# Will this change to a Trainium2 kernel pass its check?

The kernel runs 3 model parts in a row (sdxl, openelm, qwen317) on the 8 cores of one Trainium2 chip. It is written with Tile and Bass and kept as a source tree under src/, which a build step joins into one file. The check builds it, runs it in the instruction-level simulator with the race detector on, and compares the outputs with a reference. The source before the change passes.

## The change

~~~diff
--- a/src/sdxl/oproj.py
+++ b/src/sdxl/oproj.py
@@ -9,11 +9,11 @@
 def row_banks(k):
     return [k.bank("row", [P, 320])[:] for _ in range(2)]
 def own_rows_table(k):
-    table = np.zeros((64, 2, P), np.float32)
-    for j, b, i in np.ndindex(2, 2, 32):
-        table[32 * j + i, b, 64 * j + 32 * b + i] = 1
-    table = k.nc.inline_tensor(table.reshape(64, 2 * P), name="s_own_rows_table")
-    k.nc.gpsimd.dma_start(out=k.tile("s_own_rows")[0:64, :, :].rearrange("p b q -> p (b q)"), in_=table[:, :])
+    table = np.zeros((P, 2, 2, P), np.float32)
+    for j, c, b, i in np.ndindex(2, 2, 2, 32):
+        table[32 * (2 * j + c) + i, b, c, 64 * j + 32 * b + i] = 1
+    table = k.nc.inline_tensor(table.reshape(P, 4 * P), name="s_own_rows_table")
+    k.nc.gpsimd.dma_start(out=k.tile("s_own_rows")[:].rearrange("p b c q -> p (b c q)"), in_=table[:, :])
 def begin(k):
     outs, x = row_banks(k), k.tile("s_xown")
     own = lambda n, j: x[0:64, j * cfg.SPLIT : (j + 1) * cfg.SPLIT]
@@ -22,7 +22,7 @@
 def self_out(k, outs):
     nc, got, place, x1 = k.nc, k.tile("s_op_all"), k.tile("s_own_rows"), k.tile("s_x1")
     for c, out in enumerate(outs):
-        chain(nc, out, ((place[0:64, r % 2, :], got[0:64, r, c * 320 : (c + 1) * 320]) for r in range(8)), first=False)
+        chain(nc, out, ((place[:, r % 2, c, :], got[:, r, :]) for r in range(8)), first=False)
     h2, h2T = k.tile("s_h2"), k.tile("s_h2T")
     layer_norm_pair(k, halves(h2), outs, cfg.EPS, "s_ln2", lambda: warm(k, 3), lambda: warm(k, 6))
     for out, ps in zip(halves(x1), outs):
--- a/src/sdxl/plan.py
+++ b/src/sdxl/plan.py
@@ -46,9 +46,9 @@
     region("s_rec", [10], F32, "s_attn", "s_attn"),
     region("s_mix", [2, 320], BF16, "s_attn", "s_attn"),
     region("s_mixT", [2, 3, 128], BF16, "s_attn", "s_attn"),
-    region("s_op", [2, 2, 640], BF16, "s_attn", "s_oproj"),
-    region("s_op_all", [8, 640], BF16, "start", "s_oproj"),
-    region("s_own_rows", [2, 128], BF16, "start", "s_oproj"),
+    region("s_op", [4, 2, 320], BF16, "s_attn", "s_oproj"),
+    region("s_op_all", [8, 320], BF16, "start", "s_oproj"),
+    region("s_own_rows", [2, 2, 128], BF16, "start", "s_oproj"),
     region("s_memT", [16, 128], BF16, "s_attn", "s_ckv"),
     region("s_ckv", [2, 160], BF16, "s_ckv", "s_cq"),
     region("s_ckv_all", [8, 2, 160], BF16, "start", "s_cattn"),
--- a/src/sdxl/selfattn.py
+++ b/src/sdxl/selfattn.py
@@ -44,7 +44,7 @@
     for c in range(4):
         out = k.bank("mm", [P, 320])
         chain(k.nc, out[:], ((mT[:, kt, :], w[:, kt, c * 320 : (c + 1) * 320]) for kt in range(3)))
-        k.copy("av"[c % 2], op[:, c // 2, par, c % 2 * 320 : c % 2 * 320 + 320], out[:])
+        k.copy("av"[c % 2], op[:, c, par, :], out[:])
 def attend(k):
     ckv.prepare(k)
     vectors.turn(k)
@@ -54,7 +54,7 @@
     for n in range(len(PAIRS) + 2):
         if n < len(PAIRS):
             scores(k, n)
-            warm(k, (5, 3, 1, 0, 0)[n])
+            warm(k, (5, 3, 2, 1, 1)[n])
         if 0 <= n - 1 < len(PAIRS):
             turn(k, 2 * n - 2)
             turn(k, 2 * n - 1)
@@ -67,5 +67,5 @@
             partial(k, 0)
     partial(k, 1)
     src = k.tile("s_op")[:].rearrange("p j r c -> p (j r) c")
-    k.exchange.scatter("s_op_all", src, "R (S q) a c -> S (a q) R c", dst=k.tile("s_op_all")[0:64, :, :], hold="sent")
+    k.exchange.scatter("s_op_all", src, "R (S q) a c -> S (a q) R c", hold="sent")
 
~~~

## Review

The diff moves s_op_all and s_own_rows from rows 0:64 to the whole tile, reshapes s_op and drops dst from the scatter. Which lines of src name these tiles, the scatter and the hold argument?

~~~text
$ grep -rnE 's_op\b|s_op_all|s_own_rows|scatter|hold\b|def warm|warm\(' src
src/sdxl/selfattn.py:39:    mix, mT, op, w = k.tile("s_mix"), k.tile("s_mixT")[:, par], k.tile("s_op"), k.tile("s_wo")
src/sdxl/selfattn.py:57:            warm(k, (5, 3, 1, 0, 0)[n])
src/sdxl/selfattn.py:69:    src = k.tile("s_op")[:].rearrange("p j r c -> p (j r) c")
src/sdxl/selfattn.py:70:    k.exchange.scatter("s_op_all", src, "R (S q) a c -> S (a q) R c", dst=k.tile("s_op_all")[0:64, :, :], hold="sent")
src/sdxl/ckv.py:18:    k.exchange.gather("s_ckv_all", own[:].rearrange("p t c -> p (t c)"), "R p c -> S p R c", dst=k.tile("s_ckv_all")[:].rearrange("p r t c -> p r (t c)"), hold="sent")
src/sdxl/crossattn.py:45:    warm(k, 7)
src/sdxl/crossattn.py:50:    warm(k, 3)
src/sdxl/plan.py:49:    region("s_op", [2, 2, 640], BF16, "s_attn", "s_oproj"),
src/sdxl/plan.py:50:    region("s_op_all", [8, 640], BF16, "start", "s_oproj"),
src/sdxl/plan.py:51:    region("s_own_rows", [2, 128], BF16, "start", "s_oproj"),
src/sdxl/ffn.py:15:    layer_norm_pair(k, halves(h3), halves(x2), cfg.EPS, "s_ln3", lambda: warm(k, 3), lambda: warm(k, 6))
src/sdxl/ffn.py:24:        k.exchange.gather(f"s_h3T_all{par}", own[:].rearrange("p k n -> p (k n)"), "R p c -> S p R c", hold="arrived" if par == 1 else None)
src/sdxl/ffn.py:44:    k.exchange.scatter(f"s_part_all{par}", part[:].rearrange("p j h c -> p (j h) c"), "R (S q) a c -> S (a q) R c", hold="arrived" if par == 1 else None)
src/sdxl/oproj.py:15:    table = k.nc.inline_tensor(table.reshape(64, 2 * P), name="s_own_rows_table")
src/sdxl/oproj.py:16:    k.nc.gpsimd.dma_start(out=k.tile("s_own_rows")[0:64, :, :].rearrange("p b q -> p (b q)"), in_=table[:, :])
src/sdxl/oproj.py:23:    nc, got, place, x1 = k.nc, k.tile("s_op_all"), k.tile("s_own_rows"), k.tile("s_x1")
src/sdxl/oproj.py:27:    layer_norm_pair(k, halves(h2), outs, cfg.EPS, "s_ln2", lambda: warm(k, 3), lambda: warm(k, 6))
src/qwen317/inputs.py:26:    k.exchange.gather("q_hT_all", hT[:].rearrange("p n q -> p (n q)"), "R p c -> S p R c", hold="arrived")
src/qwen317/ffn.py:18:    k.exchange.scatter("q_part_all", src, "R (S q) j c -> S (j q) R c")
src/schedule.py:41:    k.exchange.open(["s_kv_peer", "s_op_all", "s_ckv_all"], held=3)
src/schedule.py:52:    warm(k, 16)
src/schedule.py:66:    warm(k, 8)
src/schedule.py:82:    warm(k, 12)
src/schedule.py:88:    warm(k, 8)
src/schedule.py:107:    warm(k, 14)
src/schedule.py:130:    warm(k, 18)
src/common/order.py:17:def warm(k, count, cols=512):
src/common/exchange.py:21:    def _broadcast(self, name, src, dst, hold=None, **form):
src/common/exchange.py:22:        dst, local = self.k.tile(name)[:] if dst is None else dst, self.local.pop() if hold else None
src/common/exchange.py:24:        self._wait(name, inc, local, self.k.nc.gpsimd.remote_dma_broadcast_local_sem_inc, src, dst, hold)
src/common/exchange.py:25:    def _wait(self, name, inc, local, local_inc, src, dst, hold):
src/common/exchange.py:26:        if hold:
src/common/exchange.py:28:        self.cc.wait_inc(self.sems[name], inc, acquire=[dst], block_collective=hold == "arrived")
src/common/exchange.py:29:    def gather(self, name, src, pattern, dst=None, hold=None):
src/common/exchange.py:30:        return self._broadcast(name, src, dst, hold, repeat=pattern)
src/common/exchange.py:31:    def scatter(self, name, src, pattern, dst=None, hold=None):
src/common/exchange.py:32:        return self._broadcast(name, src, dst, hold, rearrange=pattern)
src/openelm/attn.py:52:    k.exchange.gather("o_h2T_all", hT[:].rearrange("p m c -> p (m c)"), "R p c -> S p R c", hold="arrived")
src/openelm/ffn.py:26:    k.exchange.scatter(f"o_part_all{half}", part[:], "R (S q) j c -> S (j q) R c", dst=k.tile(f"o_part_all{half}")[0:64, :, :], hold="arrived" if half == 0 else None)
src/openelm/qkv.py:33:    k.exchange.gather("o_kvT_all", kvT[:, 0:96], "R p c -> S p R c", hold="arrived")
~~~

The grep placed the scatter in selfattn.py line 70 and the warm count in line 57. What order of engines, banks and tiles does selfattn.py use around partial and attend?

~~~text
$ cat -n src/sdxl/selfattn.py | sed -n '1,75p'
1	from src.common import vectors
2	from src.common.core import ACT, ALU, BF16, P, X
3	from src.common.linear import chain
4	from src.common.order import warm
5	from src.sdxl import ckv
6	from src.sdxl import config as cfg
7	from src.sdxl.qkv import keys, values
8	PAIRS = [((0, 0), (0, 1)), ((0, 2), (0, 3)), ((0, 4), (1, 4)), ((1, 0), (1, 1)), ((1, 2), (1, 3))]
9	LAST = {2: 0, 4: 1}
10	def scores(k, n):
11	    nc, banks = k.nc, [k.bank("mm", [P, 512]) for _ in range(2)]
12	    for half, kv in enumerate(("s_kv", "s_kv_peer")):
13	        for s, (par, h) in zip(banks, PAIRS[n]):
14	            m, rows = h // 2, slice(h % 2 * 64, h % 2 * 64 + 64)
15	            q = k.tile("s_QT")[rows, m, par:256:2]
16	            nc.tensor.matmul(s[:, half * 256 : half * 256 + 256], q, keys(k.tile(kv))[rows, m, :], start=True, stop=True)
17	    for i, s in enumerate(banks):
18	        u = 2 * n + i
19	        nmax = k.tile("s_nmax")[:, u : u + 1]
20	        nc.vector.tensor_reduce(out=nmax, in_=s[:], axis=X, op=ALU.max, negate=True)
21	        nc.scalar.activation(k.tile(f"s_P{u % 4}")[:], s[:], ACT.Exp, bias=nmax, scale=1.0)
22	def turn(k, u):
23	    p, pT, ps = k.tile(f"s_P{u % 4}"), k.tile(f"s_PT{u % 4}"), k.bank("tr", [P, 4, P], BF16)
24	    for kt in range(4):
25	        k.nc.tensor.transpose(ps[:, kt, :], p[:, kt * P : (kt + 1) * P], k.ident[:])
26	    k.copy("va"[u % 2], pT[:], ps[:])
27	def mix(k, u, outs):
28	    par, h = PAIRS[u // 2][u % 2]
29	    pT = k.tile(f"s_PT{u % 4}")
30	    for kt in range(4):
31	        V = values(k.tile("s_kv" if kt < 2 else "s_kv_peer"))
32	        k.nc.tensor.matmul(outs[par][:, h, :], pT[:, kt, :], V[:, kt % 2, h, :], start=kt == 0, stop=kt == 3)
33	def finish(k, par, outs):
34	    r = k.tile("s_rec")[:, par * 5 : par * 5 + 5]
35	    out = k.tile("s_mix")[:, par, :].rearrange("p (h e) -> p h e", e=64)
36	    k.nc.vector.reciprocal(r, outs[par][:, :, 64])
37	    k.nc.vector.tensor_mul(out, outs[par][:, :, 0:64], r.unsqueeze(2).to_broadcast([P, 5, 64]))
38	def partial(k, par):
39	    mix, mT, op, w = k.tile("s_mix"), k.tile("s_mixT")[:, par], k.tile("s_op"), k.tile("s_wo")
40	    ps = k.bank("tr", [P, 3, P], BF16)
41	    for kt, at in enumerate((0, 128, 192)):
42	        k.nc.tensor.transpose(ps[:, kt, :], mix[:, par, at : at + P], k.ident[:])
43	    k.nc.vector.tensor_copy(mT, ps[:])
44	    for c in range(4):
45	        out = k.bank("mm", [P, 320])
46	        chain(k.nc, out[:], ((mT[:, kt, :], w[:, kt, c * 320 : (c + 1) * 320]) for kt in range(3)))
47	        k.copy("av"[c % 2], op[:, c // 2, par, c % 2 * 320 : c % 2 * 320 + 320], out[:])
48	def attend(k):
49	    ckv.prepare(k)
50	    vectors.turn(k)
51	    for load in k.later:
52	        load()
53	    outs = [k.bank("acc", [P, 5, 65]) for _ in range(2)]
54	    for n in range(len(PAIRS) + 2):
55	        if n < len(PAIRS):
56	            scores(k, n)
57	            warm(k, (5, 3, 1, 0, 0)[n])
58	        if 0 <= n - 1 < len(PAIRS):
59	            turn(k, 2 * n - 2)
60	            turn(k, 2 * n - 1)
61	        if n >= 2:
62	            mix(k, 2 * n - 4, outs)
63	            mix(k, 2 * n - 3, outs)
64	            if n - 2 in LAST:
65	                finish(k, LAST[n - 2], outs)
66	        if n == len(PAIRS):
67	            partial(k, 0)
68	    partial(k, 1)
69	    src = k.tile("s_op")[:].rearrange("p j r c -> p (j r) c")
70	    k.exchange.scatter("s_op_all", src, "R (S q) a c -> S (a q) R c", dst=k.tile("s_op_all")[0:64, :, :], hold="sent")
~~~

The grep showed schedule.py line 41 opening the exchange with held=3 and several warm counts. In what order does schedule.py run the phases?

~~~text
$ cat -n src/schedule.py | sed -n '1,80p'
1	from src.common import consts, vectors
2	from src.common.arena import Arena
3	from src.common.core import Core
4	from src.common.exchange import Exchange
5	from src.common.order import Filler, warm
6	from src.common.pipeline import Sems
7	from src.common.stages import AT
8	from src.common.stream import Stream
9	from src.openelm import attn as o_attn
10	from src.openelm import ffn as o_ffn
11	from src.openelm import inputs as o_inputs
12	from src.openelm import load as o_load
13	from src.openelm import plan as o_plan
14	from src.openelm import qkv as o_qkv
15	from src.qwen317 import ffn as q_ffn
16	from src.qwen317 import inputs as q_inputs
17	from src.qwen317 import load as q_load
18	from src.qwen317 import plan as q_plan
19	from src.sdxl import ckv, crossattn, ffn, ln1, load, oproj, qkv, selfattn
20	from src.sdxl import config as cfg
21	from src.sdxl.plan import REGIONS
22	LOADS = [
23	    "s_wk", "s_wv", "s_wq", "s_mem", "s_wckv", "s_wo",
24	    *[f"s_w{n}{j}" for n in ("cq", "co", "gate", "up", "down") for j in range(2)],
25	    "o_wq0", "o_wq1", "o_wkv", "o_wo0", "o_wo1", *[f"o_w{n}{c}" for n in ("gate", "up", "down") for c in range(2)],
26	    *[f"q_wgate{j}" for j in range(6)], *[f"q_wup{j}" for j in range(6)], "q_wdown0", "q_wdown1",
27	]
28	LAST = ["s_y_all0", "o_y_all0", "o_y_all1", "q_y_all"]
29	def at(k, stage):
30	    k.arena.now = AT[stage]
31	    k.stream.pump()
32	def resume(k, stage):
33	    k.stream.gate(k.exchange.sent)
34	    at(k, stage)
35	def sdxl(k):
36	    k.pid, k.pool_pid = k.nc.sync.partition_id(), k.nc.gpsimd.partition_id()
37	    load.x_tiles(k)
38	    load.columns(k)
39	    consts.early(k, cfg.EPS)
40	    qkv.prepare(k)
41	    k.exchange.open(["s_kv_peer", "s_op_all", "s_ckv_all"], held=3)
42	    o_load.halves(k)
43	    oproj.own_rows_table(k)
44	    small = vectors.load(k) + load.own_rows(k) + consts.late(k) + q_load.row_weights(k)
45	    k.later = o_load.rope_inputs(k) + o_load.mask_inputs(k) + o_load.gains(k)
46	    k.nc.gpsimd.tensor_copy(k.tile("s_cols32")[:], k.tile("s_cols")[:])
47	    k.stream.pump(until="s_wq")
48	    k.stream.small = small
49	    k.arena.set_banks(tr=(0, 1, 6, 7), warm=(5,))
50	    at(k, "s_ln1")
51	    k.stream.flush()
52	    warm(k, 16)
53	    ln1.run(k)
54	    at(k, "s_qkv")
55	    k.arena.set_banks(tr=(0, 1), mm=(2, 3, 4, 5), acc=(6, 7), stat=(7,), row=(2, 3, 4, 5), wide_row=(2, 4), warm=(6,))
56	    qkv.run(k)
57	    k.arena.now = AT["s_attn"]
58	    load.pad(k)
59	    resume(k, "s_attn")
60	    selfattn.attend(k)
61	    k.arena.now = AT["s_ckv"]
62	    ckv.project(k)
63	    x1 = oproj.begin(k)
64	    o_load.rope(k)
65	    o_load.mask(k)
66	    warm(k, 8)
67	    resume(k, "s_oproj")
68	    oproj.self_out(k, x1)
69	    k.exchange.open(["s_h3T_all1", "s_h3T_all0", "s_part_all1"], held=2)
70	    at(k, "s_cq")
71	    ffn.prepare(k)
72	    crossattn.queries(k)
73	    at(k, "s_cattn")
74	    crossattn.attend(k)
75	    at(k, "s_co")
76	    oproj.cross_out(k)
77	    at(k, "s_ln3")
78	    ffn.norm_and_gather(k)
79	    resume(k, "s_ffn1")
80	    k.arena.set_banks(tr=(0, 1), mm=(4, 5, 2, 3), wide=(6,), stat=(7,), warm=(7,))
~~~

The grep placed warm in order.py line 17. What do warm and its neighbours in order.py write, and on which engine?

~~~text
$ cat -n src/common/order.py | sed -n '1,60p'
1	from concourse import mybir
2	from src.common.core import P
3	class Filler:
4	    def __init__(self):
5	        self.queue = []
6	    def add(self, work):
7	        self.queue.append(work)
8	    def take(self, units):
9	        while units > 0 and self.queue:
10	            try:
11	                next(self.queue[0])
12	                units -= 1
13	            except StopIteration:
14	                self.queue.pop(0)
15	    def drain(self):
16	        self.take(10**6)
17	def warm(k, count, cols=512):
18	    ps = k.bank("warm", [P, 512])
19	    for _ in range(count):
20	        k.nc.tensor.matmul(ps[:, 0:cols], k.ident[:], k.zeros[:, 0:cols], start=True, stop=True)
21	def after(tc, later, earlier, reason):
22	    info = mybir.DependencyInfo(mybir.DependencyClass.Sync, mybir.DependencyReason.DATA)
23	    tc.add_manual_dep(later, earlier.name, info, reason=reason)
~~~

Schedule.py line 55 puts acc in banks 6 and 7 and warm in bank 6, and selfattn.py line 57 now issues warm after mix has begun at n equal to 2. Where are bank and set_banks defined?

~~~text
$ grep -rnE 'def bank|set_banks|def tile\b|def copy|banks\b|class Arena|class Region' src
src/sdxl/selfattn.py:11:    nc, banks = k.nc, [k.bank("mm", [P, 512]) for _ in range(2)]
src/sdxl/selfattn.py:13:        for s, (par, h) in zip(banks, PAIRS[n]):
src/sdxl/selfattn.py:17:    for i, s in enumerate(banks):
src/sdxl/crossattn.py:6:from src.sdxl.oproj import ORDER, row_banks
src/sdxl/crossattn.py:8:    nc, h2T, qc, outs = k.nc, k.tile("s_h2T"), k.tile("s_qc"), row_banks(k)
src/sdxl/ffn.py:36:def critical(k, par, banks):
src/sdxl/ffn.py:38:    pipeline.hidden(k, banks, tiles(f"s_h3T_all{par}", "s_wgate0", "s_wgate1", "s_wup0", "s_wup1"), *hidden(k, par))
src/sdxl/ffn.py:40:        pipeline.down(k, banks, tiles(f"s_hid{par}", "s_wdown0", "s_wdown1"), k.tile(f"s_part{par}"), *down(k, par, half))
src/sdxl/ffn.py:65:def background(k, par, banks):
src/sdxl/ffn.py:66:    yield from mlp.hidden(k, banks, *hidden(k, par))
src/sdxl/ffn.py:68:        yield from mlp.down(k, banks, *down(k, par, half))
src/sdxl/oproj.py:9:def row_banks(k):
src/sdxl/oproj.py:18:    outs, x = row_banks(k), k.tile("s_xown")
src/sdxl/oproj.py:36:    mT, outs = k.tile("s_mixcT"), row_banks(k)
src/schedule.py:49:    k.arena.set_banks(tr=(0, 1, 6, 7), warm=(5,))
src/schedule.py:55:    k.arena.set_banks(tr=(0, 1), mm=(2, 3, 4, 5), acc=(6, 7), stat=(7,), row=(2, 3, 4, 5), wide_row=(2, 4), warm=(6,))
src/schedule.py:80:    k.arena.set_banks(tr=(0, 1), mm=(4, 5, 2, 3), wide=(6,), stat=(7,), warm=(7,))
src/schedule.py:85:    k.arena.set_banks(tr=(0, 1), mm=(2, 3, 6), bg=(4, 5), wide=(6, 3), acc=(7,), stat=(7,), warm=(7,))
src/schedule.py:127:    k.arena.set_banks(tr=(0, 1), mm=(2, 3, 6, 7), bg=(4, 5), wide=(0, 1), warm=(4,))
src/schedule.py:141:    with tc.sbuf_pool(name="arena", bufs=1) as sbuf, tc.psum_pool(name="banks", bufs=1) as psum, tc.manual_schedule():
src/common/arena.py:7:class Region:
src/common/arena.py:39:class Arena:
src/common/arena.py:42:        self.banks, self.turn = {}, {}
src/common/arena.py:46:    def tile(self, name):
src/common/arena.py:49:    def set_banks(self, **groups):
src/common/arena.py:50:        self.banks, self.turn = groups, dict.fromkeys(groups, 0)
src/common/arena.py:51:    def bank(self, group, shape, dtype=mybir.dt.float32):
src/common/arena.py:52:        choice = self.banks[group]
src/common/core.py:12:    def tile(self, name):
src/common/core.py:17:    def bank(self, group, shape, dtype=F32):
src/common/core.py:19:    def copy(self, engine, out, in_):
src/common/mlp.py:3:def hidden(k, banks, hid, tokens, kts, rhs, weight, mts, act, acts, bias=None):
src/common/mlp.py:6:        gate, kw = k.bank(banks, [P, tokens]), {}
src/common/mlp.py:13:        up = k.bank(banks, [P, tokens])
src/common/mlp.py:20:def down(k, banks, outs, lhs, rhs, mts, cols, engines="av"):
src/common/mlp.py:22:        ps = k.bank(banks, [P, cols])
src/common/consts.py:12:def copy(k, out, in_, engine=None):
src/common/pipeline.py:6:def hidden(k, banks, reads, hid, tokens, kts, rhs, weight, mts, act, acts, bias=None):
src/common/pipeline.py:7:    nc, sems, n_mt, depth = k.nc, k.sems, len(mts), len(k.arena.banks[banks])
src/common/pipeline.py:8:    ps = [k.bank(banks, [P, tokens]) for _ in range(depth)]
(54 lines in all)
~~~

Schedule.py line 55 and selfattn.py lines 53 to 63 raise the question of bank 6. How does arena.py place a bank or a region?

~~~text
$ cat -n src/common/arena.py | sed -n '1,80p'
1	from concourse import mybir
2	from src.common.stages import ORDER
3	SBUF_BYTES = 191 * 1024
4	BANKS = 8
5	BANK_BYTES = 2048
6	SIZES = {mybir.dt.float32: 4, mybir.dt.bfloat16: 2}
7	class Region:
8	    def __init__(self, name, shape, dtype, first, last, load=None):
9	        self.name, self.shape, self.dtype, self.first, self.last, self.offset = name, shape, dtype, first, last, None
10	        self.load = first if load is None else load
11	        size = SIZES[dtype]
12	        for n in shape[1:]:
13	            size *= n
14	        self.bytes = -(-size // 32) * 32
15	    def meets(self, other):
16	        return self.first <= other.last and other.first <= self.last
17	WEIGHTS = [(1, 1), (1, 0.5), (0.5, 0.5), (2, 1), (1, 2), (0, 1), (1, 0), (0.25, 0.5), (0.5, 1)]
18	def pack(regions, capacity=SBUF_BYTES):
19	    for n, (a, b) in enumerate(WEIGHTS):
20	        try:
21	            return place(sorted(regions, key=lambda r: -(r.bytes**a) * (r.last - r.first + 1) ** b), capacity)
22	        except MemoryError as e:
23	            if n == len(WEIGHTS) - 1:
24	                raise e
25	def place(regions, capacity):
26	    placed = []
27	    for r in regions:
28	        busy = sorted((o.offset, o.offset + o.bytes) for o in placed if o.meets(r))
29	        at = 0
30	        for lo, hi in busy:
31	            if at + r.bytes <= lo:
32	                break
33	            at = max(at, hi)
34	        if at + r.bytes > capacity:
35	            raise MemoryError(f"no room for {r.name} ({r.bytes} bytes, stages {r.first} to {r.last}) at {at}")
36	        r.offset = at
37	        placed.append(r)
38	    return {r.name: r for r in regions}
39	class Arena:
40	    def __init__(self, sbuf, psum, regions):
41	        self.sbuf, self.psum, self.regions, self.now, self.serial = sbuf, psum, pack(regions), 0, 0
42	        self.banks, self.turn = {}, {}
43	    def check(self, name):
44	        r = self.regions[name]
45	        assert r.first <= self.now <= r.last, f"{name} is planned for {ORDER[r.first]} to {ORDER[r.last]}, not {ORDER[self.now]}"
46	    def tile(self, name):
47	        r = self.regions[name]
48	        return self.sbuf.tile(list(r.shape), r.dtype, name=name, offset=r.offset)
49	    def set_banks(self, **groups):
50	        self.banks, self.turn = groups, dict.fromkeys(groups, 0)
51	    def bank(self, group, shape, dtype=mybir.dt.float32):
52	        choice = self.banks[group]
53	        first = choice[self.turn[group] % len(choice)]
54	        self.turn[group] += 1
55	        self.serial += 1
56	        return self.psum.tile(list(shape), dtype, name=f"{group}_{self.serial}", offset=first * BANK_BYTES)
~~~

Arena.py line 56 takes each bank tile at a PSUM offset given by its bank number, and schedule.py line 55 lists bank 6 for both acc and warm. Which pages of docs describe tiles that overlap, releases, or explicit offsets under a manual schedule?

~~~text
$ grep -rnE 'overlap|manual_schedule|release|deadlock|offset=' docs
(library or docs, not printed)
~~~

In docs the grep pointed to 02-tile.md lines 29 to 54 on hand-placed tiles. When does a tile's write to shared bytes wait?

~~~text
$ cat -n docs/trainium-docs/programming-models/02-tile.md | sed -n '25,100p'
(library or docs, not printed)
~~~

The Tile page says of SBUF and PSUM tiles placed with offset= that the first write to one waits until every tile that was written before it and shares its bytes has been used for the last time. Schedule.py line 141 opens manual_schedule. Which docs page describes whether it keeps program order on each engine?

~~~text
$ grep -rnE '[Mm]anual.schedul|program order|order of the code|Deadlock detected' docs/trainium-docs/programming-models
(library or docs, not printed)
~~~

In docs the grep pointed to 02-tile.md lines 182 to 206. What does manual_schedule do when a later instruction must free the bytes?

~~~text
$ cat -n docs/trainium-docs/programming-models/02-tile.md | sed -n '180,215p'
(library or docs, not printed)
~~~

Schedule.py line 55 resets the bank turns before qkv.run, load.pad, the stream, vectors.turn and ckv.prepare. Do any of the bank calls in src take acc before selfattn.py line 53?

~~~text
$ grep -rnE '\.bank\(' src
src/sdxl/selfattn.py:11:    nc, banks = k.nc, [k.bank("mm", [P, 512]) for _ in range(2)]
src/sdxl/selfattn.py:23:    p, pT, ps = k.tile(f"s_P{u % 4}"), k.tile(f"s_PT{u % 4}"), k.bank("tr", [P, 4, P], BF16)
src/sdxl/selfattn.py:40:    ps = k.bank("tr", [P, 3, P], BF16)
src/sdxl/selfattn.py:45:        out = k.bank("mm", [P, 320])
src/sdxl/selfattn.py:53:    outs = [k.bank("acc", [P, 5, 65]) for _ in range(2)]
src/sdxl/ckv.py:7:        ps = k.bank("tr", [P, 4, P], BF16)
src/sdxl/ckv.py:14:    ps = k.bank("mm", [P, 2, cfg.CK])
src/sdxl/ckv.py:28:    ps, lo = k.bank("tr", [P, 5, P], BF16), 5 * half
src/sdxl/crossattn.py:18:    view = k.bank("wide_row", [P, 2, 512])[:].rearrange("p a (m q) -> p (a m) q", q=P)
src/sdxl/crossattn.py:28:    nc, pc, pcT, tr = k.nc, k.tile("s_Pc"), k.tile("s_PcT"), k.bank("tr", [P, 5, P], BF16)
src/sdxl/crossattn.py:33:    nc, pcT, V, ps = k.nc, k.tile("s_PcT"), k.tile("s_Vc"), k.bank("acc", [P, 5, 65])
src/sdxl/ffn.py:46:    ps, x2, row = k.bank(group, [P, cfg.QUARTER]), k.tile("s_x2"), bias_row(k, "sdxl_b_down")
src/sdxl/qkv.py:16:        ps = k.bank("mm", [P, 256])
src/sdxl/qkv.py:24:        ps = k.bank("mm", [P, cfg.GROUP_COLS])
src/sdxl/ln1.py:17:        ps = k.bank("tr", [P, 256], BF16)
src/sdxl/oproj.py:10:    return [k.bank("row", [P, 320])[:] for _ in range(2)]
src/qwen317/ffn.py:21:    ps = k.bank("wide", [P, cfg.PIECE])
src/common/core.py:18:        return self.arena.bank(group, shape, dtype)
src/common/mlp.py:6:        gate, kw = k.bank(banks, [P, tokens]), {}
src/common/mlp.py:13:        up = k.bank(banks, [P, tokens])
src/common/mlp.py:22:        ps = k.bank(banks, [P, cols])
src/common/order.py:18:    ps = k.bank("warm", [P, 512])
src/common/rows.py:20:    ps = k.bank("tr", [P, len(columns), P], BF16)
src/common/vectors.py:16:    ps = k.bank("tr", [P, ROWS], BF16)
src/common/pipeline.py:8:    ps = [k.bank(banks, [P, tokens]) for _ in range(depth)]
src/common/pipeline.py:33:    ps = [k.bank(banks, [P, cols]) for _ in range(depth)]
src/common/norms.py:13:    ps = k.bank("stat", [128, 2])
src/common/norms.py:27:    ps, rstd = k.bank("stat", [128, 1]), s[:, 4:5]
src/openelm/inputs.py:18:    ps = k.bank("wide", [128, cfg.PIECE])
src/openelm/attn.py:10:    banks = [k.bank("mm", [P, 256]) for _ in range(3)]
src/openelm/attn.py:23:    outs = k.bank("acc", [P, 3, 65])
src/openelm/attn.py:25:        tr = k.bank("tr", [P, 2, P], BF16)
src/openelm/attn.py:37:    out = k.bank("wide", [P, cfg.PIECE])
src/openelm/attn.py:39:    ps = k.bank("tr", [P, 3, P], BF16)
src/openelm/ffn.py:28:    ps, got = k.bank(group, [P, cfg.PIECE]), k.tile(f"o_part_all{half}")
src/openelm/load.py:32:    ps = k.bank("stat", [P, 64])
src/openelm/qkv.py:5:    ps = k.bank("wide", [P, 320])
src/openelm/qkv.py:30:    ps = k.bank("tr", [P, 4, P], BF16)
src/openelm/qkv.py:42:    pv = k.bank("tr", [P, 2, 3, 64], BF16)
~~~

The bank list shows that nothing between schedule.py lines 55 and 60 names acc. The row map still needs the shape of the existing scatters that use 128 partitions. Which lines of plan.py and sdxl ffn.py give the s_part_all tiles that take the default dst?

~~~text
$ grep -rnE 's_part|part_all' src/sdxl
src/sdxl/plan.py:81:    region("s_part1", [4, 2, 320], BF16, "s_ffn1", "o_qkv"),
src/sdxl/plan.py:82:    region("s_part_all1", [8, 320], BF16, "s_oproj", "s_red1"),
src/sdxl/plan.py:83:    region("s_part0", [4, 2, 320], BF16, "s_red1", "q_in"),
src/sdxl/plan.py:84:    region("s_part_all0", [8, 320], BF16, "o_ffn0", "q_in"),
src/sdxl/ffn.py:32:    hid, part = k.tile(f"s_hid{par}"), k.tile(f"s_part{par}")
src/sdxl/ffn.py:40:        pipeline.down(k, banks, tiles(f"s_hid{par}", "s_wdown0", "s_wdown1"), k.tile(f"s_part{par}"), *down(k, par, half))
src/sdxl/ffn.py:43:    part = k.tile(f"s_part{par}")
src/sdxl/ffn.py:44:    k.exchange.scatter(f"s_part_all{par}", part[:].rearrange("p j h c -> p (j h) c"), "R (S q) a c -> S (a q) R c", hold="arrived" if par == 1 else None)
src/sdxl/ffn.py:53:    got, y = k.tile(f"s_part_all{par}"), k.tile(f"s_y{par}")
~~~

The lines showed that s_part1 and s_part_all1 have the new shapes of s_op and s_op_all and use the same scatter pattern. Bank 6 is decided by selfattn.py lines 53 to 65 and schedule.py line 55. Does the build refuse the order of warm at n equal to 3?

## Verdict

1. The change gives s_op_all and s_own_rows a 128-partition layout, reshapes s_op from [2, 2, 640] to [4, 2, 320], drops dst from the scatter, and raises warm's counts from (5, 3, 1, 0, 0) to (5, 3, 2, 1, 1).
2. Row map: s_op column block c equals 2j plus the half, so the scatter sends it to row 32c + 16par + q. The new table uses 32(2j + c) + i, which agrees. Shapes and pattern match s_part1 and s_part_all1 (plan.py 81-82, ffn.py 44). The semaphore and hold are unchanged; without dst the arrival wait names the whole of s_op_all (exchange.py 22, 26, 28).
3. Memory: s_op_all falls from 10240 to 5120 bytes, s_own_rows grows from 512 to 1024. Packing was not computed; out of memory stays open but unlikely.
4. Bank 6: schedule.py 55 sets acc=(6, 7), warm=(6,) and resets the turns. No acc bank is taken before selfattn.py 53, so outs[0] is in bank 6.
5. Before, warm's matmuls at n = 0, 1, 2 preceded outs[0]'s first write, mix at n = 2; later counts were 0.
6. Now warm at n = 3 writes a new tile in bank 6. Tile makes that first write wait for the last use of outs[0], which includes mix at n = 3 and 4 and finish at n = 4. manual_schedule (schedule.py 141) keeps written order on PE, where those mixes stand behind warm. PE waits on itself.
7. This weighs most: the build should stop with a deadlock.

Forecast: deadlock.

## The check

~~~text
tile_stack_sdxl_openelm_qwen317.py: 37 modules, 1468 lines
E   concourse.bass_interp.DeadlockException: Deadlock detected!
E   Tile warm_42_670 (needed by I-671, InstMatmult from src/common/order.py:20) is waiting for a slot of tag 'offset=12288 bytes=2048 bufs=1 align_bytes=32' of pool 'banks' (bufs=1); all of that tag's slots are held by acc_25_574.
E   Tile s_wco0_871 (needed by I-3715, InstRemoteWaitInc from src/common/stream.py:17) is waiting for a slot of tag 'offset=70400 bytes=12800 bufs=1 align_bytes=32' of pool 'arena' (bufs=1); live tiles on the bytes of that tag's free slots: s_PT1_618, s_PT2_638, s_PT3_645, s_kv_peer_134, s_wo_503.
E   If the tiles on a line above must be live at the same time, raise bufs= for their tag or give some of them another tag.
E   If tiles on the same bytes must be live at the same time, give one of them other bytes, for example with offset= or a larger ring window.
Core 0 deadlocked waiting for tile slot warm_42_670 (space=PSUM, bytes=262144, tag=Some("offset=12288 bytes=2048 bufs=1 align_bytes=32_banks_98")) in I-671
Core 0 deadlocked waiting for tile slot s_wco0_871 (space=SB, bytes=1638400, tag=Some("offset=70400 bytes=12800 bufs=1 align_bytes=32_arena_95")) in I-3715
(cores stuck: [0]; every core's waits and its program are in check.log)
1 failed
~~~

## Finding the cause

The build reports warm_42_670 waiting for the slot at offset 12288, which is bank 6 times 2048 bytes, held by acc_25_574. In check.log, which lines give the other instructions behind I-671?

~~~text
$ grep -rnE 'warm_|acc_|I-671|acc_2' check.log
2:Core 0, ins I-673, InstMatmult from src/sdxl/selfattn.py:25 deadlocked waiting for instruction I-671, InstMatmult from src/common/order.py:20 to start in instruction I-673
63:Core 0, ins I-703, InstMatmult from src/common/order.py:20 deadlocked waiting for instruction I-671, InstMatmult from src/common/order.py:20 to start in instruction I-703
8531:Core 0, ins I-3673, BassTilePoolBoundary (release boundary of pool banks) from src/schedule.py:141 deadlocked waiting for instruction I-671, InstMatmult from src/common/order.py:20 to complete in instruction I-3673
9591:Core 0, ins I-3674, BassTilePoolBoundary (release boundary of pool arena) from src/schedule.py:141 deadlocked waiting for instruction I-671, InstMatmult from src/common/order.py:20 to complete in instruction I-3674
11596:Core 0, ins I-4023, BassTileRelease from test_sim_stack_sdxl_openelm_qwen317.py::865 deadlocked waiting for instruction I-671, InstMatmult from src/common/order.py:20 to complete in instruction I-4023
11833:Core 0, ins I-4025, BassTileRelease from test_sim_stack_sdxl_openelm_qwen317.py::865 deadlocked waiting for instruction I-671, InstMatmult from src/common/order.py:20 to complete in instruction I-4025
12276:Core 0, ins I-4115, BassTileRelease from test_sim_stack_sdxl_openelm_qwen317.py::865 deadlocked waiting for instruction I-671, InstMatmult from src/common/order.py:20 to complete in instruction I-4115
15567:Core 0 deadlocked waiting for tile slot warm_42_670 (space=PSUM, bytes=262144, tag=Some("offset=12288 bytes=2048 bufs=1 align_bytes=32_banks_98")) in instruction I-671
18737:E   Tile warm_42_670 (needed by I-671, InstMatmult from src/common/order.py:20) is waiting for a slot of tag 'offset=12288 bytes=2048 bufs=1 align_bytes=32' of pool 'banks' (bufs=1); all of that tag's slots are held by acc_25_574.
~~~

A swap of the acc banks would put outs[1], first written at n equal to 4, in bank 6 and keep every warm. Crossattn.py line 33 takes acc too; what order of acc and warm do its lines hold?

~~~text
$ cat -n src/sdxl/crossattn.py | sed -n '1,60p'
1	from src.common.core import ACT, ALU, BF16, P, X
2	from src.common.order import warm
3	from src.common.rows import project, tiles, transposed
4	from src.sdxl import ckv
5	from src.sdxl import config as cfg
6	from src.sdxl.oproj import ORDER, row_banks
7	def queries(k):
8	    nc, h2T, qc, outs = k.nc, k.tile("s_h2T"), k.tile("s_qc"), row_banks(k)
9	    ckv.flatten(k)
10	    weight = lambda n, j: k.tile(f"s_wcq{n[0]}")[:, n[1], j * cfg.SPLIT : (j + 1) * cfg.SPLIT]
11	    project(k, outs, ORDER, lambda n: h2T[:, n[1], 64 * n[0] : 64 * n[0] + 64], weight, cfg.SPLIT, between=lambda: ckv.turn(k, 0))
12	    nc.vector.tensor_scalar_mul(qc[:, 0:320], outs[0], cfg.SCALE)
13	    nc.vector.tensor_scalar_mul(qc[:, 320:640], outs[1], cfg.SCALE)
14	    ckv.turn(k, 1)
15	    transposed(k, k.tile("s_qcT"), tiles(qc, 5))
16	def scores(k, s):
17	    nc, qcT, kcT, pc, cmax = k.nc, k.tile("s_qcT"), k.tile("s_kcT"), k.tile("s_Pc"), k.tile("s_cmax")
18	    view = k.bank("wide_row", [P, 2, 512])[:].rearrange("p a (m q) -> p (a m) q", q=P)
19	    for m in range(5):
20	        for j in range(2):
21	            rows, cols = slice(64 * s, 64 * s + 64), slice(64 * j, 64 * j + 64)
22	            nc.tensor.matmul(view[cols, m, :], qcT[rows, m, cols], kcT[rows, 5 * j + m, :], start=True, stop=True)
23	    nc.vector.tensor_reduce(out=cmax[:, 5 * s : 5 * s + 5], in_=view[:, 0:5, :], axis=X, op=ALU.max, negate=True)
24	    for m in range(5):
25	        n = 5 * s + m
26	        nc.scalar.activation(pc[:, n, :], view[:, m, :], ACT.Exp, bias=cmax[:, n : n + 1], scale=1.0)
27	def turn(k, s):
28	    nc, pc, pcT, tr = k.nc, k.tile("s_Pc"), k.tile("s_PcT"), k.bank("tr", [P, 5, P], BF16)
29	    for m in range(5):
30	        nc.tensor.transpose(tr[:, m, :], pc[:, 5 * s + m, :], k.ident[:])
31	    nc.vector.tensor_copy(pcT[:, 5 * s : 5 * s + 5, :], tr[:])
32	def mix(k, s):
33	    nc, pcT, V, ps = k.nc, k.tile("s_PcT"), k.tile("s_Vc"), k.bank("acc", [P, 5, 65])
34	    for m in range(5):
35	        for j in range(2):
36	            cols = slice(64 * j, 64 * j + 64)
37	            nc.tensor.matmul(ps[cols, m, :], pcT[:, 5 * s + m, cols], V[:, 10 * j + 2 * m + s, :], start=True, stop=True)
38	    r = k.tile("s_crec")[:, 5 * s : 5 * s + 5]
39	    nc.vector.reciprocal(r, ps[:, :, 64])
40	    out = k.tile("s_mixc")[:].rearrange("p (m s e) -> p s m e", m=5, s=2)[:, s, :, :]
41	    nc.vector.tensor_mul(out, ps[:, :, 0:64], r.unsqueeze(2).to_broadcast([P, 5, 64]))
42	def attend(k):
43	    scores(k, 0)
44	    scores(k, 1)
45	    warm(k, 7)
46	    turn(k, 0)
47	    turn(k, 1)
48	    mix(k, 0)
49	    mix(k, 1)
50	    warm(k, 3)
51	    transposed(k, k.tile("s_mixcT"), tiles(k.tile("s_mixc"), 5))
~~~

The stat group lies in bank 7, where a swap would put outs[0]. Which functions of norms.py take stat, and when are those tiles last read?

~~~text
$ cat -n src/common/norms.py | sed -n '1,75p'
1	from src.common.core import ACT, ALU
2	def stats(nc, out, pieces, small):
3	    for i, x in enumerate(pieces):
4	        nc.vector.bn_stats(small[:, i, :], x)
5	    nc.vector.bn_aggr(out, small[:, 0 : len(pieces), :])
6	def rstd_of(k, out, var, eps):
7	    k.nc.gpsimd.tensor_scalar_add(out, var, eps)
8	    k.nc.gpsimd.tensor_tensor(out=out, in0=out, in1=k.minus_half[:], op=ALU.pow)
9	def layer_norm_pair(k, outs, xs, eps, tag, early=None, meanwhile=None):
10	    nc, s = k.nc, k.tile(f"{tag}_small")
11	    raw, mv, d, rstd = s[:, 0:12].rearrange("p (a b) -> p a b", b=6), s[:, 12:14], s[:, 16:17], s[:, 17:18]
12	    stats(nc, mv, xs, raw)
13	    ps = k.bank("stat", [128, 2])
14	    nc.tensor.matmul(ps[:], k.ones32[0:1, :], k.eps_row[0:1, :], start=True, stop=False)
15	    if early:
16	        early()
17	    nc.tensor.matmul(ps[:], k.sums[64], mv, start=False, stop=True)
18	    nc.vector.tensor_sub(d, mv[:, 0:1], ps[:, 0:1])
19	    nc.vector.scalar_tensor_tensor(out=d, in0=d, scalar=d, in1=ps[:, 1:2], op0=ALU.mult, op1=ALU.add)
20	    nc.gpsimd.tensor_tensor(out=rstd, in0=d, in1=k.minus_half[:], op=ALU.pow)
21	    for out, x in zip(outs, xs):
22	        nc.vector.tensor_scalar(out=out, in0=x, scalar1=ps[:, 0:1], scalar2=rstd, op0=ALU.subtract, op1=ALU.mult)
23	    if meanwhile:
24	        meanwhile()
25	def rms_split(k, out, x, eps, width, parts, tag, gain=None, meanwhile=None):
26	    nc, s, sq = k.nc, k.tile(f"{tag}_small"), k.tile(f"{tag}_sq")
27	    ps, rstd = k.bank("stat", [128, 1]), s[:, 4:5]
28	    for n, (sums, cols) in enumerate(parts):
29	        nc.scalar.activation(sq[:, cols], x[:, cols], ACT.Square, accum_out=s[:, n : n + 1])
30	    for n, (sums, cols) in enumerate(parts):
31	        nc.tensor.matmul(ps[:], sums, s[:, n : n + 1], start=n == 0, stop=n == len(parts) - 1)
32	    nc.vector.tensor_scalar(out=rstd, in0=ps[:], scalar1=1.0 / width, scalar2=eps, op0=ALU.mult, op1=ALU.add)
33	    nc.gpsimd.tensor_tensor(out=rstd, in0=rstd, in1=k.minus_half[:], op=ALU.pow)
34	    if gain is None:
35	        nc.vector.tensor_scalar_mul(out, x, rstd)
36	    else:
37	        nc.vector.scalar_tensor_tensor(out=out, in0=x, scalar=rstd, in1=gain, op0=ALU.mult, op1=ALU.mult)
38	    if meanwhile:
39	        meanwhile()
~~~

Openelm load.py line 32 takes a stat bank, and schedule.py lines 64 and 65 call o_load between ckv.project and self_out. Which function of openelm load.py holds line 32, and is its PSUM tile last read there?

~~~text
$ cat -n src/openelm/load.py | sed -n '1,75p'
1	import numpy as np
2	from concourse import bass
3	from src.common.consts import copy
4	from src.common.core import ALU, P
5	from src.openelm import config as cfg
6	from src.sdxl.load import blocked, tiled
7	def token_tables():
8	    c, row, key = np.arange(8)[:, None], np.arange(P)[None, :] % 32, np.arange(256)
9	    own = 128 * (row // 16) + 16 * c + row % 16
10	    keys = 128 * (key // 16 % 2) + 16 * (key // 32) + key % 16
11	    return own.astype(np.float32), keys.astype(np.float32)[None, :]
12	def mask_inputs(k):
13	    own, keys = token_tables()
14	    own, keys = k.nc.inline_tensor(own, name="o_own_tokens"), k.nc.inline_tensor(keys, name="o_key_tokens")
15	    own = copy(k, k.tile("o_qtok")[:], own[bass.ds(k.pool_pid, 1), :].rearrange("a p -> p a"), k.nc.gpsimd)
16	    return [own, copy(k, k.tile("o_ktok")[:], keys[0, :].partition_broadcast(P), k.nc.gpsimd)]
17	def mask(k):
18	    nc, qtok, ktok, out = k.nc, k.tile("o_qtok"), k.tile("o_ktok"), k.tile("o_mask")
19	    nc.vector.tensor_scalar(out=out[:], in0=ktok[:], scalar1=qtok[:], scalar2=cfg.MASKED, op0=ALU.is_gt, op1=ALU.mult)
20	def rope_inputs(k):
21	    ins, raw, g, out = k.ins, k.tile("o_cs_in"), k.tile("o_g_in"), []
22	    for n, name in enumerate(("openelm_cos", "openelm_sin")):
23	        for half in range(2):
24	            src = ins[name][bass.ds(k.pool_pid * 16 + 128 * half, 16), :]
25	            out.append(copy(k, raw[16 * half : 16 * half + 16, 32 * n : 32 * n + 32], src, k.nc.gpsimd))
26	    for n, name in enumerate(("openelm_g_qn", "openelm_g_kn")):
27	        out.append(copy(k, g[:, n, :], ins[name][:].partition_broadcast(P), k.nc.gpsimd))
28	    return out
29	def rope(k):
30	    nc, raw, cs, g, out = k.nc, k.tile("o_cs_in"), k.tile("o_cs32"), k.tile("o_g_in"), k.tile("o_rope")
31	    nc.vector.tensor_copy(cs[:32, :], raw[:32, :])
32	    ps = k.bank("stat", [P, 64])
33	    nc.tensor.matmul(ps[:], k.sums[32][:32, :], cs[:32, :], start=True, stop=True)
34	    cos, sin = ps[:, 0:32], ps[:, 32:64]
35	    for head in (0, 3):
36	        gain, scale = g[:, head // 3, :], cfg.SCALE if head < 3 else 1.0
37	        for lo, hi, sign in ((0, 32, -1.0), (32, 0, 1.0)):
38	            into, other = slice(lo, lo + 32), slice(hi, hi + 32)
39	            nc.vector.scalar_tensor_tensor(out=out[:, 0, head, into], in0=cos, scalar=scale, in1=gain[:, into], op0=ALU.mult, op1=ALU.mult)
40	            nc.vector.scalar_tensor_tensor(out=out[:, 1, head, into], in0=sin, scalar=scale * sign, in1=gain[:, other], op0=ALU.mult, op1=ALU.mult)
41	    for head in (1, 2):
42	        nc.vector.tensor_copy(out[:, :, head, :], out[:, :, 0, :])
43	def gains(k):
44	    out = []
45	    for name in ("g_a", "g_m"):
46	        row = k.tile(f"o_row_{name}")
47	        for j in range(4):
48	            src = k.ins[f"openelm_{name}"][j * cfg.PIECE : (j + 1) * cfg.PIECE]
49	            out.append(copy(k, row[32 * j : 32 * j + 32, :], src.partition_broadcast(32), k.nc.gpsimd))
50	    return out
51	def halves(k):
52	    nc = k.nc
53	    half_rows = np.zeros((64, 2, P), np.float32)
54	    for j, half, q in np.ndindex(4, 2, 16):
55	        half_rows[16 * j + q, half, 32 * j + 16 * half + q] = 1
56	    table = nc.inline_tensor(half_rows.reshape(64, 2 * P), name="o_half_rows")
57	    nc.gpsimd.dma_start(out=k.tile("o_halves")[0:64, :, :].rearrange("p h q -> p (h q)"), in_=table[:, :])
58	def pad(k):
59	    for c in range(2):
60	        k.nc.gpsimd.memset(k.tile(f"o_wdown{c}")[0:64, 3, :], 0.0)
61	def weights(k):
62	    w = lambda name: k.ins[f"openelm_w_{name}"]
63	    whole, out = (lambda t: t[:]), {}
64	    for j in range(4):
65	        rows = slice(j * cfg.PIECE, (j + 1) * cfg.PIECE)
66	        for name in ("q", "gate", "up"):
67	            out.setdefault(f"o_w{name}{j // 2}", []).append((lambda t, j=j: t[:, j % 2, :, :], blocked(w(name)[rows, :], 3)))
68	        for n, name in enumerate(("k", "v")):
69	            out.setdefault("o_wkv", []).append((lambda t, j=j, n=n: t[:, n, j, :, :], blocked(w(name)[rows, :], 3)))
70	    for c in range(2):
71	        cols = slice(c * 768, (c + 1) * 768)
72	        out[f"o_wo{c}"] = [(whole, tiled(w("o")[:, cols]))]
73	        out[f"o_wdown{c}"] = [(lambda t: t[:, 0:3, :], tiled(w("down")[0:384, cols])), (lambda t: t[64:128, 3, :], w("down")[384:448, cols])]
74	    return out
~~~

The four outputs showed that warm_42 is the new matmul's tile, that crossattn takes its two acc tiles between its two warm calls, and that rope and layer_norm_pair last read their stat tiles at load.py line 40 and norms.py line 22. Which sinks does check.log list besides I-671?

~~~text
$ grep -rnE 'Found sink|waiting for tile slot|I-3715' check.log
532:Core 0, ins I-3716, InstNoOp from src/common/stream.py:17 deadlocked waiting for instruction I-3715, InstRemoteWaitInc from src/common/stream.py:17 to start in instruction I-3716
534:Core 0, ins I-873, BassTileCriticalSection from src/common/stream.py:17 deadlocked waiting for instruction I-3715, InstRemoteWaitInc from src/common/stream.py:17 to start in instruction I-873
536:Core 0, ins I-879, InstRemoteWaitInc from src/common/stream.py:17 deadlocked waiting for instruction I-3715, InstRemoteWaitInc from src/common/stream.py:17 to complete in instruction I-879
1992:Core 0, ins I-1258, InstTensorTensor from src/sdxl/ffn.py:23 deadlocked waiting for instruction I-3715, InstRemoteWaitInc from src/common/stream.py:17 to start in instruction I-1258
2422:Core 0, ins I-3836, InstRemoteWaitInc from src/common/stream.py:17 deadlocked waiting for instruction I-3715, InstRemoteWaitInc from src/common/stream.py:17 to start in instruction I-3836
2729:Core 0, ins I-1649, InstMemset from src/openelm/load.py:60 deadlocked waiting for instruction I-3715, InstRemoteWaitInc from src/common/stream.py:17 to start in instruction I-1649
2731:Core 0, ins I-1651, InstMemset from src/openelm/load.py:60 deadlocked waiting for instruction I-3715, InstRemoteWaitInc from src/common/stream.py:17 to start in instruction I-1651
10827:Core 0, ins I-3674, BassTilePoolBoundary (release boundary of pool arena) from src/schedule.py:141 deadlocked waiting for instruction I-3715, InstRemoteWaitInc from src/common/stream.py:17 to complete in instruction I-3674
15567:Core 0 deadlocked waiting for tile slot warm_42_670 (space=PSUM, bytes=262144, tag=Some("offset=12288 bytes=2048 bufs=1 align_bytes=32_banks_98")) in instruction I-671
15568:Core 0 deadlocked waiting for tile slot s_wco0_871 (space=SB, bytes=1638400, tag=Some("offset=70400 bytes=12800 bufs=1 align_bytes=32_arena_95")) in instruction I-3715
(734 lines in all)
~~~

The message names s_wco0_871 as a second waiting tile, needed from stream.py line 17. What does stream.py gate there, and does it follow from the attention tiles or stand as a second cycle?

~~~text
$ cat -n src/common/stream.py | sed -n '1,50p'
1	from src.common.order import after
2	def by_block(out, src):
3	    if len(src.shape) < 3 or src.ap[1][0] == src.shape[-1]:
4	        return [(out, src)]
5	    return [(out[:, m], src[:, m]) for m in range(src.shape[1])]
6	class Stream:
7	    def __init__(self, k, loads, depth=4):
8	        self.k, self.todo, self.count, self.gates, self.small = k, list(loads), 0, [], []
9	        self.sems = [k.tc.alloc_semaphore(f"stream{n}") for n in range(depth)]
10	    def gate(self, inst):
11	        self.gates = [inst.ins]
12	    def start(self, small=3):
13	        k, (name, parts) = self.k, self.todo.pop(0)
14	        tile, sem = k.tile(name), self.sems[self.count % len(self.sems)]
15	        self.count += 1
16	        pieces = [piece for part, src in parts for piece in by_block(part(tile), src)]
17	        with k.tc.tile_critical(name=f"load_{name}", done={(sem, 16 * len(pieces)): [tile]}) as section:
18	            for part, src in pieces:
19	                k.nc.sync.dma_start(out=part, in_=src).then_inc(sem, 16)
20	        for inst in self.gates:
21	            after(k.tc, section, inst, "the stream pauses for an exchange")
22	        for _ in range(min(small, len(self.small))):
23	            self.small.pop(0)()
24	    def flush(self):
25	        while self.small:
26	            self.small.pop(0)()
27	    def pump(self, until=None):
28	        k = self.k
29	        while self.todo and k.arena.regions[self.todo[0][0]].load <= k.arena.now:
30	            name = self.todo[0][0]
31	            self.start()
32	            if name == until:
33	                break
~~~

The message names as live on the bytes of the free slots of s_wco0's tag s_wo, s_kv_peer and three s_PT tiles; stream.py loads s_wco0 behind a gate, so it is likely a follow-on of I-671. Does taking the acc banks in reverse order inside attend pass the check with the warm counts kept?

The build names warm_42, needed by I-671 (order.py line 20), as waiting for the slot at offset 12288 = 6 * 2048, held by acc_25. Schedule.py line 55 gives warm bank 6 and acc banks 6 and 7, so outs[0] of selfattn.py line 53 lies in bank 6. Mix first writes outs[0] at n = 2; its last readers are in finish(0) at n = 4, after the mix of u = 4. The change to the counts in selfattn.py line 57 makes warm issue one matmul at n = 3 and at n = 4. I-671's first write waits for that finish, but manual_schedule keeps PE in written order, so the mixes of n = 3 and n = 4 that finish needs stand behind I-671; check.log shows I-673 (selfattn.py line 25) and I-703, another warm, waiting for it.

~~~diff
--- a/src/sdxl/selfattn.py
+++ b/src/sdxl/selfattn.py
@@ -50,7 +50,7 @@
     vectors.turn(k)
     for load in k.later:
         load()
-    outs = [k.bank("acc", [P, 5, 65]) for _ in range(2)]
+    outs = [k.bank("acc", [P, 5, 65]) for _ in range(2)][::-1]
     for n in range(len(PAIRS) + 2):
         if n < len(PAIRS):
             scores(k, n)
~~~

The check likely passes. outs[0] moves to bank 7 and outs[1] to bank 6; PAIRS puts outs[1]'s first write in the mix of u = 5 at n = 4, after that step's warm, so the five warm steps precede it in PE order. The wait for s_wco0 should vanish with it.

~~~text
tile_stack_sdxl_openelm_qwen317.py: 37 modules, 1468 lines
Relative error of output 0 in the simulator: 5.029e-03
Relative error of output 1 in the simulator: 6.229e-03
Relative error of output 2 in the simulator: 7.345e-03
1 passed
~~~

## Why

In src/sdxl/selfattn.py, attend takes two acc tiles, and schedule.py line 55 put the first, outs[0], in bank 6, which warm also uses. Mix first writes outs[0] at n = 2, and finish(0) reads it at n = 4. With the change's counts, warm also issues a matmul at n = 3, whose tile, warm_42, needs bank 6 while acc_25 holds it. The mixes of n = 3 and n = 4 that finish(0) needs are written after that matmul on PE, inside manual_schedule, and Tile's scheduler reported a deadlock at the build. Reversing the two acc banks alone, with the new counts and layout kept, made the check pass. In attend, warm matmuls written before the first write of the acc tile in their bank held, while one written between that tile's first write and its last use failed.

Read before the verdict: src/sdxl/selfattn.py:1-75, src/schedule.py:1-80, src/common/order.py:1-60, src/common/arena.py:1-80, docs/trainium-docs/programming-models/02-tile.md:25-100, docs/trainium-docs/programming-models/02-tile.md:180-215.
